# Will this change to a Trainium2 kernel pass its check?

The kernel runs 3 model parts in a row (vith, minicpm2, bitnet) on the 8 cores of one Trainium2 chip. It is written with Tile and Bass and kept as a source tree under src/, which a build step joins into one file. The check builds it, runs it in the instruction-level simulator with the race detector on, and compares the outputs with a reference. The source before the change passes.

## The change

~~~diff
--- a/src/bitnet/plan.py
+++ b/src/bitnet/plan.py
@@ -16,13 +16,13 @@
     Load("b_wu", "bitnet_w_up", "(p k) n -> p k n"),
 ]
 def plan(a):
-    a.buf("b_kn", (P, PAIRS // 4, 4, c.HD), BF16, "v_qkv", "v_ffnB")
+    a.buf("b_kn", (P, PAIRS // 4, 4, c.HD), BF16, "v_qkv", "m_ffnA2")
     a.buf("b_kT", (P, PAIRS, PAST), BF16, "v_out", "b_attn")
     a.buf("b_vn", (PAST, PAIRS, c.HD), BF16, "m_qkvB", "b_attn")
     a.buf("b_wqkv", (P, c.TILES, Q_OWN + 2 * KV_OWN), BF16, "m_qkvA", "b_qkv")
-    a.buf("b_wo", (P, c.TILES, Q_OWN), BF16, "m_ffnB", "b_out")
+    a.buf("b_wo", (P, c.TILES, Q_OWN), BF16, "m_ffnA", "b_out")
     a.buf("b_wg", (P, c.TILES, FF_OWN), BF16, "m_ffnB", "b_ffn")
-    a.buf("b_wu", (P, c.TILES, FF_OWN), BF16, "b_out", "b_ffn", over="v_hidden")
+    a.buf("b_wu", (P, c.TILES, FF_OWN), BF16, "b_out", "b_ffn")
     a.buf("b_wd", (c.FF_P, CORES, c.FF_TILES, Q_OWN), BF16, "b_attn", "end")
     a.buf("b_rope", (P, P), BF16, "start", "b_attn")
     a.buf("b_gm", (c.T, Q_OWN), BF16, "start", "b_out")
--- a/src/common/down.py
+++ b/src/common/down.py
@@ -7,10 +7,9 @@
 def hidden(k, cfg, g, f):
     last = f == cfg.FF_TILES - 1
     return k.buf(f"{cfg.name}_last{g.name}")[:] if last else k.buf(f"{cfg.name}_hid{g.name}")[:, f, :]
-def partial(k, cfg, g, w, w_tile, part):
-    nc, tokens, hid = k.nc, g.tokens, [hidden(k, cfg, g, f) for f in range(cfg.FF_TILES)]
-    tiles = (*(k.buf(f"{cfg.name}_{n}{g.name}") for n in ("hid", "last")), w_tile, part)
-    for a in range(0, cfg.TILES, PAIR):
+def partial(k, name, moving, w, buffers, part):
+    nc, (rows, tokens), n = k.nc, moving[0].shape, part.shape[2]
+    for a in range(0, n, PAIR):
         bank, acc = k.banks.whole("mm", (P, PAIR, tokens))
         out = part[:, :, a : a + PAIR, :].rearrange("p s m t -> p m s t")
         moved = acc.rearrange("p m (s t) -> p m s t", s=CORES)
@@ -18,14 +17,18 @@
             groups = []
             for m in range(PAIR):
                 cols = slice((a + m) * P, (a + m + 1) * P)
-                groups.append((acc[:, m, :], [(w[: cfg.FF_P, f, cols], hid[f]) for f in range(cfg.FF_TILES)]))
+                groups.append((acc[:, m, :], [(w[:rows, i, cols], x) for i, x in enumerate(moving)]))
             if not a:
                 return accumulate_last(nc, groups)
             return [accumulate(nc, *g) for g in groups][-1]
         def move(on_dve):
             return nc.vector.tensor_copy(out, moved) if on_dve else nc.scalar.copy(out, moved)
-        k.pipeline.step("down", (bank, *tiles), fill, move)
+        k.pipeline.step(name, (bank, *buffers, part), fill, move)
         yield
+def project(k, cfg, g, w, w_tile, part):
+    moving = [hidden(k, cfg, g, f) for f in range(cfg.FF_TILES)]
+    buffers = [k.buf(f"{cfg.name}_{n}{g.name}") for n in ("hid", "last")]
+    yield from partial(k, "down", moving, w, (*buffers, w_tile), part)
 def folded(k, recv):
     tiles, mine = recv.shape[2], recv.shape[3]
     acc = k.bank("ac", (P, tiles, mine))
--- a/src/common/softmax.py
+++ b/src/common/softmax.py
@@ -21,7 +21,7 @@
         k.nc.tensor.transpose(ps[:, b, :], it.p[:, b * P : (b + 1) * P], k.buf("ident")[:])
     it.pT = k.scratch((P, 4, P), BF16, "pT", 2)
     k.copy(it.pT[:, : it.blocks, :], ps)
-def attend(k, cfg, chunks, blocks_of, scores, values, out_of, done):
+def attend(k, cfg, chunks, blocks_of, scores, values, out_of, done=lambda t: None):
     heads = cfg.HEADS
     items = [Item(t, h, blocks_of(t)) for t in chunks for h in range(heads)]
     rows = {t: Rows(k, cfg, out_of(t)) for t in chunks}
--- a/src/minicpm2/attention.py
+++ b/src/minicpm2/attention.py
@@ -1,6 +1,5 @@
 from src.common import softmax
-from src.common.dims import CORES, P
-from src.common.exchange import box, scatter_mix
+from src.common.dims import P
 from src.minicpm2.config import C as c
 def query(k, h):
     rows = slice(c.HD, P) if h == 1 else slice(0, c.HD)
@@ -15,9 +14,5 @@
         nc.tensor.matmul(ps[:, here], lhsT=k.buf("ident")[:], rhs=k.buf("causal")[:], start=False, stop=True)
     def out_of(t):
         return mix[:, t - g.first, :].rearrange("p (h e) -> p h e", h=c.HEADS)
-    def done(t):
-        if t == g.range[-1]:
-            out = box(k, f"{g.name}1", CORES, c.COLS)[: g.mine]
-            scatter_mix(k, out, mix[:])
-    yield from softmax.attend(k, c, g.range, lambda t: t + 1, scores, lambda it, b: k.buf("m_v")[:, b, :], out_of, done)
+    yield from softmax.attend(k, c, g.range, lambda t: t + 1, scores, lambda it, b: k.buf("m_v")[:, b, :], out_of)
 
--- a/src/minicpm2/config.py
+++ b/src/minicpm2/config.py
@@ -3,4 +3,5 @@
 TURNED = 32
 Q, K = C.COLS, C.HD
 IN_TILES = 10
+MIX_P, MIX_TILES = 96, Q // 96
 
--- a/src/minicpm2/ffn.py
+++ b/src/minicpm2/ffn.py
@@ -26,7 +26,7 @@
         yield
 def run(k, g):
     yield from up(k, g)
-    yield from down.partial(k, c, g, k.buf("m_wdown"), k.buf("m_wdown"), k.buf("m_part"))
+    yield from down.project(k, c, g, k.buf("m_wdown"), k.buf("m_wdown"), k.buf("m_part"))
 def send(k, g):
     scatter_tiles(k, arrived(k, g), k.buf("m_part")[:])
 def arrived(k, g):
--- a/src/minicpm2/out_proj.py
+++ b/src/minicpm2/out_proj.py
@@ -1,10 +1,25 @@
-from src.common import norms, residual, vectors
-from src.common.dims import CORES
-from src.common.exchange import box, tiles
+from src.common import down, norms, vectors
+from src.common.dims import BF16, CORES, P
+from src.common.exchange import box, scatter_tiles, tiles
+from src.common.residual import add_scaled
 from src.minicpm2.config import C as c
+from src.minicpm2.config import MIX_P, MIX_TILES
+def turn(k, g):
+    mix, out = k.buf(f"m_mix{g.name}"), k.buf(f"m_mixT{g.name}")
+    ps = k.bank("tr", (MIX_P, MIX_TILES, g.tokens), BF16)
+    for t in range(g.chunks):
+        for i in range(MIX_TILES):
+            k.nc.tensor.transpose(ps[:, i, t * P : (t + 1) * P], mix[:, t, i * MIX_P : (i + 1) * MIX_P], k.buf("ident")[:])
+    k.copy(out[:], ps)
 def project(k, g):
-    mix = box(k, f"{g.name}1", c.D)[: g.mine]
-    yield from residual.project(k, c, mix, [k.buf("m_wo0"), k.buf("m_wo1")], k.buf(f"m_mixT{g.name}"), k.buf(f"m_x{g.name}")[:], k.buf(f"m_x1{g.name}")[:])
+    turn(k, g)
+    yield
+    mixT, w, part = k.buf(f"m_mixT{g.name}"), k.buf("m_wo"), k.buf("m_sum")
+    yield from down.partial(k, "out", [mixT[:, i, :] for i in range(MIX_TILES)], w, (mixT, w), part)
+    scatter_tiles(k, box(k, f"{g.name}1", CORES, c.TILES, g.mine), part[:])
+def finish(k, g):
+    acc = down.folded(k, box(k, f"{g.name}1", CORES, c.TILES, g.mine))
+    add_scaled(k, k.buf(f"m_x1{g.name}")[:], acc, c.Y_SCALE, k.buf(f"m_x{g.name}")[:])
 def normalize(k, g):
     x1, h2 = k.buf(f"m_x1{g.name}")[:], k.buf(f"m_h2{g.name}")[:]
     k.nc.vector.tensor_mul(h2, x1, norms.over_tokens(vectors.cols(k, "minicpm2_g_m"), g.mine))
--- a/src/minicpm2/plan.py
+++ b/src/minicpm2/plan.py
@@ -3,16 +3,17 @@
 from src.common.groups import GROUPS
 from src.common.stream import Load
 from src.minicpm2.config import C as c
-from src.minicpm2.config import K, Q, TURNED
+from src.minicpm2.config import K, MIX_P, MIX_TILES, Q, TURNED
 ALL = ("core_a", "core_b", "hbm")
 SHARDS = {f"minicpm2_{n}": (None, ALL) for n in ("w_q", "w_k", "w_v", "w_gate", "w_up")}
-SHARDS["minicpm2_w_down"] = (ALL, None)
+SHARDS |= {f"minicpm2_{n}": (ALL, None) for n in ("w_o", "w_down")}
 VECTORS = [("minicpm2_g_a", c.TILES, P), ("minicpm2_g_m", c.TILES, P)]
 LOADS = [
     Load("m_wqkv", "minicpm2_w_q", cols=(0, Q)),
     Load("m_wqkv", "minicpm2_w_k", cols=(Q, Q + K)),
     Load("m_wqkv", "minicpm2_w_v", cols=(Q + K, Q + 2 * K)),
 ]
+OUT_LOADS = [Load("m_wo", "minicpm2_w_o", p=MIX_P)]
 DOWN_LOADS = [Load("m_wdown", "minicpm2_w_down", p=c.FF_P)]
 PHASES = {"A": ("v_ffnB", "m_qkvA", "m_qkvB", "m_ffnA", "m_ffnB"), "B": ("m_qkvA", "m_qkvB", "m_ffnA2", "b_attn", "b_out")}
 def plan(a):
@@ -21,9 +22,9 @@
     a.buf("m_perm", (P, P), BF16, "start", "m_qkvB")
     a.buf("m_sign", (P, 3), F32, "start", "v_attn")
     a.buf("m_wqkv", (P, c.TILES, Q + 2 * K), BF16, "v_qkv", "m_qkvB")
-    for half in range(2):
-        a.buf(f"m_wo{half}", (P, c.TILES // 2, c.D), BF16, "v_out", "m_ffnA2")
-    a.buf("m_wgu", (P, 2, c.TILES, c.FF_TILES * c.FF_P), BF16, "m_qkvA", "b_attn", over="v_hidden")
+    a.buf("m_wo", (MIX_P, MIX_TILES, c.D), BF16, "v_qkv", "m_ffnA2")
+    a.buf("m_sum", (P, CORES, c.TILES, GROUPS[0].mine), BF16, "m_qkvB", "m_ffnA2")
+    a.buf("m_wgu", (P, 2, c.TILES, c.FF_TILES * c.FF_P), BF16, "v_out", "b_attn")
     a.buf("m_wdown", (c.FF_P, c.FF_TILES, c.D), BF16, "v_ffnA", "b_out")
     a.buf("m_qA", (P, c.T), BF16, "m_qkvA", "m_qkvB")
     a.buf("m_qB", (c.HD, c.T), BF16, "m_qkvA", "m_qkvB")
@@ -35,16 +36,12 @@
         a.buf(f"m_x{g.name}", (P, c.TILES, n), BF16, arrive, "m_ffnA2")
         a.buf(f"m_h{g.name}", (P, c.TILES, n), BF16, arrive, attn)
         a.buf(f"m_mix{g.name}", (P, g.chunks, c.COLS), BF16, attn, out)
-        a.buf(f"m_mixT{g.name}", (P, c.TILES, n), BF16, out, out)
+        a.buf(f"m_mixT{g.name}", (MIX_P, MIX_TILES, g.tokens), BF16, out, out)
         a.buf(f"m_x1{g.name}", (P, c.TILES, n), F32, out, leave)
         a.buf(f"m_h2{g.name}", (P, c.TILES, n), BF16, out, ffn)
         down.plan(a, c, g, *{"A": ("m_ffnA", "m_ffnA"), "B": ("m_ffnB2", "b_out")}[g.name])
         a.buf(f"m_y{g.name}", (P, c.TILES, n), BF16, leave, "b_ffn")
         a.buf(f"m_rows{g.name}", (n, c.D + (1024 if g is GROUPS[0] else 0)), BF16, leave, "b_ffn")
-def load_out(k, stream, half):
-    tile, n = k.buf(f"m_wo{half}"), c.TILES // 2
-    src = k.ins["minicpm2_w_o"].rearrange("(p k) n -> p k n", p=P)[:, half * n : (half + 1) * n, :]
-    stream.fill(tile, [(tile[:], src)])
 def load_hidden(k, stream):
     tile = k.buf("m_wgu")
     copies = [(tile[:, i], k.ins[n].rearrange("(k p) n -> p k n", p=P)) for i, n in enumerate(("minicpm2_w_gate", "minicpm2_w_up"))]
--- a/src/schedule.py
+++ b/src/schedule.py
@@ -78,33 +78,29 @@
 WINDOWS = [
     900, *[430] * 7,
     *[350] * 3, *[300] * 4,
-    *[350] * 4, *[350] * 5, *[400] * 7,
+    *[400] * 3, *[280] * 4, *[250] * 7,
     500, 400, 400, 400, 700, 700, *[400] * 4, *[400] * 6, 0,
 ]
 def load_later(k, stream):
     issue = lambda loads: lambda: stream.issue(loads)
-    out = lambda half: lambda: m_plan.load_out(k, stream, half)
     hidden, values, down = (lambda f=f: f(k, stream) for f in (m_plan.load_hidden, b_cache.load_values, b_plan.load_down))
-    first, b = (out(0), out(1), hidden, issue(m_plan.DOWN_LOADS)), b_plan.LOADS
+    first, b = (hidden, issue(m_plan.DOWN_LOADS)), b_plan.LOADS
     stream.later(WINDOWS, *first, issue(b[:3]), values, issue(b[3:4]), issue(b[4:5]), issue(b[5:]), down)
 def vith_middle(k, stream):
     b_cache.load_keys(k, stream)
-    stream.issue(m_plan.LOADS)
+    stream.issue(m_plan.LOADS + m_plan.OUT_LOADS)
     load_later(k, stream)
-    run(v_attention.run(k))
+    run(weave(v_attention.run(k), *spread(v_ffn.fold_bias(k), 1)))
     stream.window()
     run(v_out_proj.project(k, A))
     run(weave(v_out_proj.normalize(k, A), *spread(v_out_proj.project(k, B), 1)))
     k.keys = b_cache.turn_keys(k)
-    fill = chain(call(v_ffn.fold_bias, k), limit(k.keys, 5))
-    run(weave(v_out_proj.normalize(k, B), *spread(fill, 1, times=3, count=2)))
-    keep_warm(k, 2)
+    run(weave(v_out_proj.normalize(k, B), *spread(limit(k.keys, 5), 1, times=3, count=2)))
 def vith_to_minicpm2(k, stream):
     scale = m_qkv.scale_weights(k)
     run(weave(v_ffn.run(k, A), *spread(stream.windows(7), 2), *spread(scale, 1, times=6, count=2)))
     first = chain(call(v_handover.finish, k, A), m_norm_in.run(k, A))
     run(weave(v_ffn.run(k, B), (5, first, 2), (6, first, 1), (7, first, 0)))
-    run(k.keys)
     run(weave(m_qkv.heads(k, A), *spread(stream.windows(3), 3)))
     v_handover.finish(k, B)
     second = m_norm_in.run(k, B)
@@ -112,16 +108,20 @@
     loads = stream.windows(4)
     run(weave(m_attention.run(k, A), (1, second, 1), (2, second, 0), *spread(loads, 4)))
 def minicpm2(k, stream):
-    project, norms = m_out_proj.project(k, A), m_out_proj.normalize(k, A)
-    project = weave(project, *spread(stream.windows(4), 1))
-    run(weave(m_qkv.heads(k, B), (2, chain(project, limit(norms, 1)), 0), (3, norms, 1), (4, norms, 0)))
-    ffn = m_ffn.run(k, A)
-    run(weave(m_attention.run(k, B), *spread(ffn, 3), *spread(stream.windows(5), 4)))
+    run(m_out_proj.project(k, A))
+    heads = weave(m_qkv.heads(k, B), *spread(stream.windows(3), 2))
+    run(limit(heads, 4))
+    norms, ffn = m_out_proj.normalize(k, A), m_ffn.run(k, A)
+    m_out_proj.finish(k, A)
+    run(limit(norms, 1), weave(heads, (1, norms, 0)))
+    run(weave(m_attention.run(k, B), *spread(ffn, 3), *spread(stream.windows(4), 5)))
+    run(limit(ffn, 2), m_out_proj.project(k, B))
     run(weave(ffn, *spread(stream.windows(7), 1)))
     m_ffn.send(k, A)
-    run(m_out_proj.project(k, B))
+    m_out_proj.finish(k, B)
     rows = chain(*(v_handover.turn_rows(k, g) for g in (A, B)))
     run(weave(m_out_proj.normalize(k, B), *spread(rows, 1, times=2, count=2)))
+    run(k.keys)
     run(b_norm_in.run(k))
 def minicpm2_to_bitnet(k, stream):
     ffn = m_ffn.run(k, B)
--- a/src/vith/ffn.py
+++ b/src/vith/ffn.py
@@ -12,6 +12,7 @@
     acc = k.bank("st", (P, n))
     for f in range(n):
         accumulate(nc, acc[:, f : f + 1], [(w[:, i, f * P : (f + 1) * P], b[:, i : i + 1]) for i in range(c.TILES)])
+        yield
     nc.vector.tensor_add(k.buf("v_bup")[:], acc, vectors.cols(k, "vith_b_up"))
 def up(k, g):
     nc, h = k.nc, box(k, f"{g.name}0", CORES, c.TILES, g.mine)
@@ -29,6 +30,6 @@
 def run(k, g):
     part = k.buf("v_part")
     yield from up(k, g)
-    yield from down.partial(k, c, g, plan.w_down(k), k.buf("v_hidden"), part)
+    yield from down.project(k, c, g, plan.w_down(k), k.buf("v_hidden"), part)
     scatter_tiles(k, box(k, f"{g.name}1", CORES, c.TILES, g.mine), part[:])
 
~~~

## Review

The diff rewrites lifetimes in the plan files and the order of steps in src/schedule.py. Which order of steps surrounds the changed functions there?

~~~text
$ cat -n src/schedule.py | sed -n '76,155p'
76	    small = chain(*(call(v_norm_in.turn_own_rows, k, g) for g in (A, B)), m_rope.make(k), call(b_rope.make, k))
77	    run(weave(v_qkv.run(k, B), *spread(small, 2)))
78	WINDOWS = [
79	    900, *[430] * 7,
80	    *[350] * 3, *[300] * 4,
81	    *[350] * 4, *[350] * 5, *[400] * 7,
82	    500, 400, 400, 400, 700, 700, *[400] * 4, *[400] * 6, 0,
83	]
84	def load_later(k, stream):
85	    issue = lambda loads: lambda: stream.issue(loads)
86	    out = lambda half: lambda: m_plan.load_out(k, stream, half)
87	    hidden, values, down = (lambda f=f: f(k, stream) for f in (m_plan.load_hidden, b_cache.load_values, b_plan.load_down))
88	    first, b = (out(0), out(1), hidden, issue(m_plan.DOWN_LOADS)), b_plan.LOADS
89	    stream.later(WINDOWS, *first, issue(b[:3]), values, issue(b[3:4]), issue(b[4:5]), issue(b[5:]), down)
90	def vith_middle(k, stream):
91	    b_cache.load_keys(k, stream)
92	    stream.issue(m_plan.LOADS)
93	    load_later(k, stream)
94	    run(v_attention.run(k))
95	    stream.window()
96	    run(v_out_proj.project(k, A))
97	    run(weave(v_out_proj.normalize(k, A), *spread(v_out_proj.project(k, B), 1)))
98	    k.keys = b_cache.turn_keys(k)
99	    fill = chain(call(v_ffn.fold_bias, k), limit(k.keys, 5))
100	    run(weave(v_out_proj.normalize(k, B), *spread(fill, 1, times=3, count=2)))
101	    keep_warm(k, 2)
102	def vith_to_minicpm2(k, stream):
103	    scale = m_qkv.scale_weights(k)
104	    run(weave(v_ffn.run(k, A), *spread(stream.windows(7), 2), *spread(scale, 1, times=6, count=2)))
105	    first = chain(call(v_handover.finish, k, A), m_norm_in.run(k, A))
106	    run(weave(v_ffn.run(k, B), (5, first, 2), (6, first, 1), (7, first, 0)))
107	    run(k.keys)
108	    run(weave(m_qkv.heads(k, A), *spread(stream.windows(3), 3)))
109	    v_handover.finish(k, B)
110	    second = m_norm_in.run(k, B)
111	    run(limit(second, 1))
112	    loads = stream.windows(4)
113	    run(weave(m_attention.run(k, A), (1, second, 1), (2, second, 0), *spread(loads, 4)))
114	def minicpm2(k, stream):
115	    project, norms = m_out_proj.project(k, A), m_out_proj.normalize(k, A)
116	    project = weave(project, *spread(stream.windows(4), 1))
117	    run(weave(m_qkv.heads(k, B), (2, chain(project, limit(norms, 1)), 0), (3, norms, 1), (4, norms, 0)))
118	    ffn = m_ffn.run(k, A)
119	    run(weave(m_attention.run(k, B), *spread(ffn, 3), *spread(stream.windows(5), 4)))
120	    run(weave(ffn, *spread(stream.windows(7), 1)))
121	    m_ffn.send(k, A)
122	    run(m_out_proj.project(k, B))
123	    rows = chain(*(v_handover.turn_rows(k, g) for g in (A, B)))
124	    run(weave(m_out_proj.normalize(k, B), *spread(rows, 1, times=2, count=2)))
125	    run(b_norm_in.run(k))
126	def minicpm2_to_bitnet(k, stream):
127	    ffn = m_ffn.run(k, B)
128	    run(m_handover.turn_rows(k, A))
129	    b_norm_in.send_rows(k)
130	    v_handover.send_rows(k)
131	    run(b_qkv.scale_weights(k), limit(ffn, 1), stream.windows(1))
132	    b_norm_in.in_order(k)
133	    b_qkv.run(k)
134	    b_qkv.send(k)
135	    run(weave(limit(ffn, 3), *spread(stream.windows(3), 1)))
136	    b_attention.turn_heads(k)
137	    gpsimd_behind(k, k.buf("b_cols")[:, 0, :])
138	    m_handover.send_rows(k, A)
139	    run(weave(b_attention.attend(k), *spread(stream.windows(2), 1)))
140	    b_attention.send(k)
141	    v_handover.store(k)
142	    m_handover.store(k, A)
143	    run(weave(limit(ffn, 4), *spread(stream.windows(4), 1)))
144	    b_out_proj.project(k)
145	    b_out_proj.send(k)
146	    run(weave(ffn, *spread(stream.windows(6), 1)))
147	    m_ffn.send(k, B)
148	def bitnet(k, stream):
149	    b_out_proj.turn(k)
150	    run(stream.windows(1))
151	    b_out_proj.inverse_rms(k)
152	    b_ffn.up(k)
153	    b_ffn.send(k)
154	    m_handover.finish(k, B)
155	    run(m_handover.turn_rows(k, B))
~~~

Lines 107 and 125 of src/schedule.py show where run(k.keys) stood and where it moves, but these lines do not define where phase names begin or end. The diff calls a.buf with first and last phases and drops over=. How does the arena place buffers, and does the end phase count as live?

~~~text
$ cat -n src/common/arena.py | sed -n '1,80p'
1	import random
2	from dataclasses import dataclass
3	from src.common.dims import P, size
4	LIMIT = 184 * 1024
5	GRAIN = 64
6	ORDERS = 600
7	@dataclass
8	class Buffer:
9	    name: str
10	    shape: tuple
11	    dtype: object
12	    first: int
13	    last: int
14	    over: str = ""
15	    offset: int = -1
16	    held: int = -1
17	    @property
18	    def bytes(self):
19	        n = size(self.dtype)
20	        for d in self.shape[1:]:
21	            n *= d
22	        return -(-n // GRAIN) * GRAIN
23	    def meets(self, other):
24	        return self.first <= max(other.last, other.held) and other.first <= max(self.last, self.held)
25	def fit(order):
26	    done, offsets = [], {}
27	    for b in order:
28	        at = 0
29	        for o in sorted((o for o in done if o.meets(b)), key=lambda o: offsets[o.name]):
30	            if offsets[o.name] - at >= b.bytes:
31	                break
32	            at = max(at, offsets[o.name] + o.bytes)
33	        offsets[b.name] = at
34	        done.append(b)
35	    return offsets
36	class Arena:
37	    def __init__(self, stages):
38	        self.at = {s: i for i, s in enumerate(stages)}
39	        self.buffers, self.tiles, self.pool = {}, {}, None
40	    def buf(self, name, shape, dtype, first, last, over=""):
41	        assert name not in self.buffers and shape[0] <= P, name
42	        b = self.buffers[name] = Buffer(name, tuple(shape), dtype, self.at[first], self.at[last], over)
43	        if over:
44	            base = self.buffers[over]
45	            assert max(base.last, base.held) < b.first and b.bytes <= base.bytes, name
46	            base.held = b.last
47	    def solve(self):
48	        rng, best = random.Random(1), None
49	        for n in range(ORDERS):
50	            noise = {b.name: 1 + (0.6 * rng.random() if n else 0) for b in self.buffers.values()}
51	            order = sorted((b for b in self.buffers.values() if not b.over), key=lambda b: (-b.bytes * noise[b.name], b.first, b.name))
52	            offsets = fit(order)
53	            peak = max(offsets[b.name] + b.bytes for b in order)
54	            if best is None or peak < best[0]:
55	                best = (peak, offsets)
56	            if peak <= LIMIT:
57	                break
58	        self.peak = best[0]
59	        assert self.peak <= LIMIT, f"SBUF plan needs {self.peak} bytes"
60	        for b in self.buffers.values():
61	            b.offset = best[1][b.over or b.name]
62	    def open(self, pool):
63	        self.pool = pool
64	    def tile(self, name):
65	        if name not in self.tiles:
66	            b = self.buffers[name]
67	            self.tiles[name] = self.pool.tile(list(b.shape), b.dtype, name=name, tag=name, offset=b.offset)
68	        return self.tiles[name]
~~~

The arena lets buffers share bytes only when their inclusive stage ranges are disjoint, and tile() allocates at first use (src/common/arena.py lines 23-35 and 64-68). So a use outside the declared range is the hazard. Which m_ buffers are declared, with which ranges, and where is the stage list?

~~~text
$ grep -rnE 'a\.buf\(|STAGES|stages|Arena|"m_ffnA2"' src
src/main.py:5:from src.common.arena import Arena
src/main.py:13:    arena = Arena(schedule.PHASES)
src/minicpm2/plan.py:17:PHASES = {"A": ("v_ffnB", "m_qkvA", "m_qkvB", "m_ffnA", "m_ffnB"), "B": ("m_qkvA", "m_qkvB", "m_ffnA2", "b_attn", "b_out")}
src/minicpm2/plan.py:19:    a.buf("m_cs_rows", (P, 2, CHUNKS, TURNED), BF16, "start", "v_attn")
src/minicpm2/plan.py:20:    a.buf("m_cs", (P, 2, 2, c.T), BF16, "start", "m_qkvB")
src/minicpm2/plan.py:21:    a.buf("m_perm", (P, P), BF16, "start", "m_qkvB")
src/minicpm2/plan.py:22:    a.buf("m_sign", (P, 3), F32, "start", "v_attn")
src/minicpm2/plan.py:23:    a.buf("m_wqkv", (P, c.TILES, Q + 2 * K), BF16, "v_qkv", "m_qkvB")
src/minicpm2/plan.py:25:        a.buf(f"m_wo{half}", (P, c.TILES // 2, c.D), BF16, "v_out", "m_ffnA2")
src/minicpm2/plan.py:26:    a.buf("m_wgu", (P, 2, c.TILES, c.FF_TILES * c.FF_P), BF16, "m_qkvA", "b_attn", over="v_hidden")
src/minicpm2/plan.py:27:    a.buf("m_wdown", (c.FF_P, c.FF_TILES, c.D), BF16, "v_ffnA", "b_out")
src/minicpm2/plan.py:28:    a.buf("m_qA", (P, c.T), BF16, "m_qkvA", "m_qkvB")
src/minicpm2/plan.py:29:    a.buf("m_qB", (c.HD, c.T), BF16, "m_qkvA", "m_qkvB")
src/minicpm2/plan.py:30:    a.buf("m_kk", (P, c.T), BF16, "m_qkvA", "m_qkvB")
src/minicpm2/plan.py:31:    a.buf("m_v", (P, CHUNKS, c.HD), BF16, "m_qkvA", "m_qkvB")
src/minicpm2/plan.py:32:    a.buf("m_part", (P, CORES, c.TILES, GROUPS[0].mine), BF16, "m_ffnA", "b_out")
src/minicpm2/plan.py:35:        a.buf(f"m_x{g.name}", (P, c.TILES, n), BF16, arrive, "m_ffnA2")
src/minicpm2/plan.py:36:        a.buf(f"m_h{g.name}", (P, c.TILES, n), BF16, arrive, attn)
src/minicpm2/plan.py:37:        a.buf(f"m_mix{g.name}", (P, g.chunks, c.COLS), BF16, attn, out)
src/minicpm2/plan.py:38:        a.buf(f"m_mixT{g.name}", (P, c.TILES, n), BF16, out, out)
src/minicpm2/plan.py:39:        a.buf(f"m_x1{g.name}", (P, c.TILES, n), F32, out, leave)
src/minicpm2/plan.py:40:        a.buf(f"m_h2{g.name}", (P, c.TILES, n), BF16, out, ffn)
src/minicpm2/plan.py:42:        a.buf(f"m_y{g.name}", (P, c.TILES, n), BF16, leave, "b_ffn")
src/minicpm2/plan.py:43:        a.buf(f"m_rows{g.name}", (n, c.D + (1024 if g is GROUPS[0] else 0)), BF16, leave, "b_ffn")
src/schedule.py:36:    "m_qkvA", "m_qkvB", "m_ffnA", "m_ffnA2", "m_ffnB", "m_ffnB2", "b_qkv", "b_attn", "b_out", "b_ffn", "end",
src/common/down.py:5:    arena.buf(f"{cfg.name}_hid{g.name}", (cfg.FF_P, cfg.FF_TILES - 1, g.tokens), BF16, first, last)
src/common/down.py:6:    arena.buf(f"{cfg.name}_last{g.name}", (cfg.FF_P, g.tokens), BF16, first, last)
src/common/arena.py:36:class Arena:
src/common/arena.py:37:    def __init__(self, stages):
src/common/arena.py:38:        self.at = {s: i for i, s in enumerate(stages)}
src/common/weave.py:1:def run(*stages):
src/common/weave.py:2:    for s in stages:
src/common/weave.py:5:def chain(*stages):
src/common/weave.py:6:    for s in stages:
src/common/consts.py:5:    arena.buf("ident", (P, P), BF16, first, last)
src/common/consts.py:6:    arena.buf("ident32", (P, P), F32, first, last)
src/common/consts.py:7:    arena.buf("ones", (P, P), BF16, first, last)
src/common/consts.py:8:    arena.buf("ones32", (P, P), F32, first, last)
src/common/consts.py:9:    arena.buf("power", (P, P), F32, first, last)
src/common/consts.py:10:    arena.buf("warm", (P, 512), BF16, first, last)
(94 lines in all)
~~~

The grep showed src/schedule.py line 36 of the stage list and the m_ ranges, but cut the rest of its 94 lines. The diff starts b_wo at m_ffnA and extends b_kn to m_ffnA2, and moves windows. How are phases and weave steps written ahead of line 76?

~~~text
$ cat -n src/schedule.py | sed -n '1,76p'
1	from src.bitnet import attention as b_attention
2	from src.bitnet import cache as b_cache
3	from src.bitnet import ffn as b_ffn
4	from src.bitnet import norm_in as b_norm_in
5	from src.bitnet import out_proj as b_out_proj
6	from src.bitnet import plan as b_plan
7	from src.bitnet import qkv as b_qkv
8	from src.bitnet import rope as b_rope
9	from src.common import consts, vectors
10	from src.common.exchange import Wire
11	from src.common.groups import A, B
12	from src.common.matmul import keep_warm
13	from src.common.order import gpsimd_behind
14	from src.common.pipeline import Pipeline
15	from src.common.stream import Stream
16	from src.common.weave import call, chain, limit, run, spread, weave
17	from src.minicpm2 import attention as m_attention
18	from src.minicpm2 import ffn as m_ffn
19	from src.minicpm2 import handover as m_handover
20	from src.minicpm2 import norm_in as m_norm_in
21	from src.minicpm2 import out_proj as m_out_proj
22	from src.minicpm2 import plan as m_plan
23	from src.minicpm2 import qkv as m_qkv
24	from src.minicpm2 import rope as m_rope
25	from src.minicpm2.config import C as M
26	from src.vith import attention as v_attention
27	from src.vith import ffn as v_ffn
28	from src.vith import handover as v_handover
29	from src.vith import norm_in as v_norm_in
30	from src.vith import out_proj as v_out_proj
31	from src.vith import plan as v_plan
32	from src.vith import qkv as v_qkv
33	from src.vith.config import C as V
34	PHASES = [
35	    "start", "v_qkv", "v_attn", "v_out", "v_ffnA", "v_ffnB",
36	    "m_qkvA", "m_qkvB", "m_ffnA", "m_ffnA2", "m_ffnB", "m_ffnB2", "b_qkv", "b_attn", "b_out", "b_ffn", "end",
37	]
38	DRAM = {"y0": (V.T, V.D), "y1": (M.T, M.D)}
39	SENDS = 25
40	def program(k, stack):
41	    stream, k.pipeline = Stream(k), Pipeline(k)
42	    vith_start(k, stream)
43	    k.wire = Wire(k, stack, SENDS, DRAM)
44	    vith_middle(k, stream)
45	    vith_to_minicpm2(k, stream)
46	    minicpm2(k, stream)
47	    minicpm2_to_bitnet(k, stream)
48	    bitnet(k, stream)
49	def vith_start(k, stream):
50	    pid = k.nc.gpsimd.partition_id()
51	    v_norm_in.load(k)
52	    v_norm_in.load_gains(k)
53	    stream.issue(v_plan.QKV_LOADS)
54	    v_norm_in.load_bias(k)
55	    vectors.load(k)
56	    m_rope.load(k)
57	    b_rope.load(k)
58	    b_out_proj.load_gain(k)
59	    stream.issue(v_plan.LOADS)
60	    v_plan.load_hidden(k, stream)
61	    consts.make(k)
62	    v_norm_in.load_own_rows(k, pid)
63	    stats = [v_norm_in.statistics(k, t) for t in A.range]
64	    for t, (low, r) in zip(A.range, stats):
65	        v_norm_in.apply(k, t, low, r)
66	    stats = [v_norm_in.statistics(k, t) for t in B.range[:1]]
67	    keep_warm(k, 12)
68	    v_norm_in.prepare(k)
69	    run(v_norm_in.turn(k, A, 1))
70	    stats += [v_norm_in.statistics(k, t) for t in B.range[1:]]
71	    for t, (low, r) in zip(B.range, stats):
72	        v_norm_in.apply(k, t, low, r)
73	    vectors.turn(k)
74	    v_qkv.prepare(k)
75	    run(weave(v_qkv.run(k, A), *spread(v_norm_in.turn(k, B, 0), 3, count=3)))
76	    small = chain(*(call(v_norm_in.turn_own_rows, k, g) for g in (A, B)), m_rope.make(k), call(b_rope.make, k))
~~~

The diff calls stream.issue, stream.later, stream.window and stream.windows, and imports Load from src/common/stream.py. How does a window choose which tile's DMA to issue, and at which program position is the tile first allocated?

~~~text
$ cat -n src/common/stream.py | sed -n '1,80p'
1	from dataclasses import dataclass
2	from src.common.dims import P, size
3	RING = 8
4	FULL = (RING, 512 * 1024)
5	WINDOW = (6, 160 * 1024)
6	@dataclass
7	class Load:
8	    buf: str
9	    src: str
10	    layout: str = "(k p) n -> p k n"
11	    p: int = P
12	    cols: tuple = ()
13	class Stream:
14	    def __init__(self, k):
15	        self.k, self.n, self.at = k, 0, 0
16	        self.depth, self.piece = FULL
17	        self.sems = [k.tc.alloc_semaphore(f"stream{i}") for i in range(RING)]
18	        self.gate, self.open = k.tc.alloc_semaphore("gate"), 0
19	        self.todo, self.sizes, self.left = [], None, 0
20	    def later(self, kbs, *loads):
21	        self.depth, self.piece = WINDOW
22	        self.todo, self.sizes, self.next = list(loads), [kb * 1024 for kb in kbs], 0
23	        self.left = self.sizes[0]
24	    def window(self, n=1):
25	        for _ in range(n):
26	            with self.k.tc.tile_critical(name=f"window{self.open}", done={}):
27	                self.k.nc.tensor.nop().then_inc(self.gate, 1)
28	            self.open += 1
29	        while self.todo and self.next < self.open:
30	            self.todo.pop(0)()
31	    def windows(self, times):
32	        for _ in range(times):
33	            self.window()
34	            yield
35	    def fill(self, tile, copies):
36	        pieces = [(self._window_of(d), d, s) for dst, src in copies for d, s in split(dst, src, self.piece)]
37	        sync, self.n, opened = self.k.nc.sync, self.n + 1, 0
38	        sems = [self.sems[(self.at + i) % self.depth] for i in range(min(self.depth, len(pieces)))]
39	        self.at += len(pieces)
40	        done = {(s, 16 * len(range(j, len(pieces), self.depth))): [tile[:]] for j, s in enumerate(sems)}
41	        with self.k.tc.tile_critical(name=f"load{self.n}", done=done):
42	            for i, (window, dst, src) in enumerate(pieces):
43	                sem, turn = sems[i % self.depth], i // self.depth
44	                if turn:
45	                    sync.wait_ge(sem, 16 * turn)
46	                if window > opened:
47	                    sync.wait_ge(self.gate, window)
48	                    opened = window
49	                sync.dma_start(out=dst, in_=src).then_inc(sem, 16)
50	    def _window_of(self, dst):
51	        if self.sizes is None:
52	            return 0
53	        while self.left <= 0 and self.next + 1 < len(self.sizes):
54	            self.next += 1
55	            self.left += self.sizes[self.next]
56	        self.left -= total(dst)
57	        return self.next + 1
58	    def issue(self, loads):
59	        for buf in dict.fromkeys(load.buf for load in loads):
60	            tile, copies = self.k.buf(buf), []
61	            for load in (x for x in loads if x.buf == buf):
62	                src = self.k.ins[load.src].rearrange(load.layout, p=load.p)
63	                a, b = load.cols or (0, src.shape[2])
64	                copies.append((tile[: load.p, :, a:b], src))
65	            self.fill(tile, copies)
66	def total(v):
67	    n = size(v.dtype)
68	    for d in v.shape:
69	        n *= d
70	    return n
71	def split(dst, src, most):
72	    k, n = dst.shape[1], -(-total(dst) // most)
73	    step = max(1, k // n)
74	    whole = [(dst[:, i : min(i + step, k)], src[:, i : min(i + step, k)]) for i in range(0, k, step)]
75	    parts = -(-n // k)
76	    if parts == 1 or len(dst.shape) != 3:
77	        return whole
78	    wide = -(-dst.shape[2] // parts)
79	    return [(d[:, :, a : a + wide], s[:, :, a : a + wide]) for d, s in whole for a in range(0, dst.shape[2], wide)]
80	def burst(k, name, tile, copies, engine):
~~~

Windows gate the pieces of each load queued by stream.later on sync (src/common/stream.py lines 42-57) and a fill is emitted where its turn in todo comes; line 27 opens the gate on the tensor engine. The hazard is a consumer ahead of its gate. Which dimensions, bitnet buffer ranges and load lists decide this?

~~~text
$ grep -rnE 'a\.buf\(|^[A-Z_, ]+ = |^C = |Load\(|def load_|weave|    (D|T|FF|HD|HEADS|COLS|TILES|FF_P|FF_TILES)\b' src/bitnet
src/bitnet/config.py:3:C = Layer("bitnet", T=96, D=2560, HEADS=20, HD=128, FF_P=128, FF_TILES=4, EPS=1e-6, SCALE=0.088388348)
src/bitnet/config.py:4:IN_TILES = 12
src/bitnet/config.py:5:KV = 5
src/bitnet/config.py:6:GROUP = C.HEADS // KV
src/bitnet/config.py:7:SEQ = C.T // CORES
src/bitnet/config.py:8:PAST = 128
src/bitnet/config.py:9:PAIRS = SEQ * KV
src/bitnet/config.py:10:Q_OWN, KV_OWN = C.D // CORES, KV * C.HD // CORES
src/bitnet/config.py:11:FF_OWN = 3456 // CORES
src/bitnet/config.py:12:FF_LAST = FF_OWN - 3 * C.FF_P
src/bitnet/config.py:13:SENDERS = C.T // 16
src/bitnet/rope.py:4:HALF = c.HD // 2
src/bitnet/plan.py:5:ALL = ("core_a", "core_b", "hbm")
src/bitnet/plan.py:6:SHARDS = {f"bitnet_{n}": (None, ALL) for n in ("w_q", "w_k", "w_v", "w_o", "w_gate", "w_up", "w_down")}
src/bitnet/plan.py:9:VECTORS = [("bitnet_g_a", c.TILES, P)]
src/bitnet/plan.py:10:LOADS = [
src/bitnet/plan.py:11:    Load("b_wqkv", "bitnet_w_q", cols=(0, Q_OWN)),
src/bitnet/plan.py:12:    Load("b_wqkv", "bitnet_w_k", cols=(Q_OWN, Q_OWN + KV_OWN)),
src/bitnet/plan.py:13:    Load("b_wqkv", "bitnet_w_v", cols=(Q_OWN + KV_OWN, Q_OWN + 2 * KV_OWN)),
src/bitnet/plan.py:14:    Load("b_wo", "bitnet_w_o"),
src/bitnet/plan.py:15:    Load("b_wg", "bitnet_w_gate", "(p k) n -> p k n"),
src/bitnet/plan.py:16:    Load("b_wu", "bitnet_w_up", "(p k) n -> p k n"),
src/bitnet/plan.py:19:    a.buf("b_kn", (P, PAIRS // 4, 4, c.HD), BF16, "v_qkv", "v_ffnB")
src/bitnet/plan.py:20:    a.buf("b_kT", (P, PAIRS, PAST), BF16, "v_out", "b_attn")
src/bitnet/plan.py:21:    a.buf("b_vn", (PAST, PAIRS, c.HD), BF16, "m_qkvB", "b_attn")
src/bitnet/plan.py:22:    a.buf("b_wqkv", (P, c.TILES, Q_OWN + 2 * KV_OWN), BF16, "m_qkvA", "b_qkv")
src/bitnet/plan.py:23:    a.buf("b_wo", (P, c.TILES, Q_OWN), BF16, "m_ffnB", "b_out")
src/bitnet/plan.py:24:    a.buf("b_wg", (P, c.TILES, FF_OWN), BF16, "m_ffnB", "b_ffn")
src/bitnet/plan.py:25:    a.buf("b_wu", (P, c.TILES, FF_OWN), BF16, "b_out", "b_ffn", over="v_hidden")
src/bitnet/plan.py:26:    a.buf("b_wd", (c.FF_P, CORES, c.FF_TILES, Q_OWN), BF16, "b_attn", "end")
src/bitnet/plan.py:27:    a.buf("b_rope", (P, P), BF16, "start", "b_attn")
src/bitnet/plan.py:28:    a.buf("b_gm", (c.T, Q_OWN), BF16, "start", "b_out")
src/bitnet/plan.py:29:    a.buf("b_rms", (P, c.T), F32, "b_out", "b_ffn")
src/bitnet/plan.py:30:    a.buf("b_rms_diag", (c.T, c.T), F32, "b_out", "b_ffn")
src/bitnet/plan.py:31:    a.buf("b_cs_row", (2, P), BF16, "start", "v_attn")
src/bitnet/plan.py:32:    a.buf("b_cs", (P, 2), F32, "start", "v_attn")
src/bitnet/plan.py:33:    a.buf("b_h", (P, IN_TILES, OWN), BF16, "m_ffnB", "b_qkv")
src/bitnet/plan.py:34:    a.buf("b_hT", (P, IN_TILES, c.T), BF16, "m_ffnB", "b_qkv")
src/bitnet/plan.py:35:    a.buf("b_qkv", (c.T, Q_OWN + 2 * KV_OWN), BF16, "m_ffnB", "b_attn")
src/bitnet/plan.py:36:    a.buf("b_cols", (P, c.HEADS + 2 * KV, SEQ), BF16, "b_attn", "b_attn")
(57 lines in all)
~~~

The diff reads c.TILES, c.D and FF_P from config objects and GROUPS from src/common/groups.py, and drops over=v_hidden. Which values do the dimension names take?

~~~text
$ grep -rnE '^(C|P|CORES|GROUPS|A|B|CHUNKS|PAIR|BANKS?)\b.*=|def (TILES|FF_TILES|FF_P|COLS|mine|tokens|chunks|range)|^def (weave|spread|limit|buf|load_hidden|w_down)|^    (D|T|FF|HD|HEADS|COLS|TILES|FF_P|FF_TILES|tokens|mine|first)\b|a\.buf\("v_|^    return .*//|\bConfig\(|Group\(|Model\(' src
src/minicpm2/config.py:2:C = Layer("minicpm2", T=512, D=1536, HEADS=3, HD=64, FF_P=120, FF_TILES=4, EPS=1e-6, SCALE=0.125, Y_SCALE=0.194)
src/minicpm2/plan.py:48:def load_hidden(k, stream):
src/schedule.py:88:    first, b = (out(0), out(1), hidden, issue(m_plan.DOWN_LOADS)), b_plan.LOADS
src/schedule.py:105:    first = chain(call(v_handover.finish, k, A), m_norm_in.run(k, A))
src/common/down.py:3:PAIR = 2
src/common/transpose.py:3:    tokens = rows.shape[0]
src/common/layer.py:5:    T: int
src/common/layer.py:6:    D: int
src/common/layer.py:7:    HEADS: int
src/common/layer.py:8:    HD: int
src/common/layer.py:9:    FF_P: int
src/common/layer.py:10:    FF_TILES: int
src/common/layer.py:15:    def TILES(self):
src/common/layer.py:18:    def COLS(self):
src/common/arena.py:12:    first: int
src/common/groups.py:6:    first: int
src/common/groups.py:9:    def tokens(self):
src/common/groups.py:12:    def mine(self):
src/common/groups.py:18:    def range(self):
src/common/groups.py:20:A, B = Group("A", 0, 2), Group("B", 2, 2)
src/common/groups.py:21:GROUPS = (A, B)
src/common/dims.py:2:P = 128
src/common/dims.py:3:CORES = 8
src/common/dims.py:10:CHUNKS = 4
src/common/weave.py:11:def limit(steps, n):
src/common/weave.py:16:def weave(main, *script):
src/common/weave.py:28:def spread(steps, first, every=1, times=100, count=1):
src/vith/config.py:2:C = Layer("vith", T=512, D=1280, HEADS=2, HD=80, FF_P=128, FF_TILES=5, EPS=1e-6, SCALE=0.111803399)
src/vith/plan.py:28:    a.buf("v_x", (P, CHUNKS, c.D), BF16, "start", "v_qkv")
src/vith/plan.py:29:    a.buf("v_h", (P, CHUNKS, c.D), BF16, "start", "v_qkv")
src/vith/plan.py:30:    a.buf("v_hT", (P, c.TILES, c.T), BF16, "start", "v_qkv")
src/vith/plan.py:31:    a.buf("v_gb", (P, 2, c.TILES), BF16, "start", "v_qkv")
src/vith/plan.py:32:    a.buf("v_gb32", (P, 2, c.TILES), F32, "start", "v_qkv")
src/vith/plan.py:33:    a.buf("v_bq", (P, c.HEADS), F32, "start", "v_qkv")
src/vith/plan.py:34:    a.buf("v_bup", (P, c.FF_TILES), F32, "v_qkv", "v_ffnB")
src/vith/plan.py:35:    a.buf("v_bv", (1, c.COLS), BF16, "start", "v_qkv")
src/vith/plan.py:38:    a.buf("v_wo", (P, c.TILES, c.D), BF16, "start", "v_out")
src/vith/plan.py:39:    a.buf("v_hidden", (P, 2, c.FF_TILES * c.D), BF16, "start", "v_ffnB")
src/vith/plan.py:40:    a.buf("v_qT", (c.HD, c.HEADS, c.T), BF16, "v_qkv", "v_attn")
src/vith/plan.py:41:    a.buf("v_kT", (c.HD, c.HEADS, c.T), BF16, "v_qkv", "v_attn")
(47 lines in all)
~~~

src/minicpm2/config.py line 2 gives four up tiles and T 512. Other hazards are m_v and m_qA under b_wo, and the A1 and B1 boxes. Which planners enter buffers into the arena's placement?

~~~text
$ grep -rnE '(a|arena)\.buf\((f"(\{|v)|"v_|"b_(cols|[aefimopsuxy]|qkv|row|h2)|[^"f])|\.plan\(|"ones|first, last\):|for .* in .*(GROUPS|range)\(?.*:$' src
src/main.py:14:    consts.plan(arena, schedule.PHASES[0], schedule.PHASES[-1])
src/main.py:15:    vectors.plan(arena, schedule.PHASES[0], schedule.PHASES[-1])
src/main.py:17:    exchange.plan(arena, schedule.PHASES[0], schedule.PHASES[-1])
src/main.py:18:    v_plan.plan(arena)
src/main.py:19:    m_plan.plan(arena)
src/main.py:20:    b_plan.plan(arena)
src/minicpm2/rope.py:14:    for b in range(4):
src/minicpm2/rope.py:20:    for i in range(2):
src/minicpm2/rope.py:24:        for t in range(CHUNKS):
src/minicpm2/rope.py:26:        for tile in range(2):
src/minicpm2/rope.py:32:    for i in range(2):
src/minicpm2/plan.py:24:    for half in range(2):
src/minicpm2/plan.py:33:    for g in GROUPS:
src/minicpm2/plan.py:41:        down.plan(a, c, g, *{"A": ("m_ffnA", "m_ffnA"), "B": ("m_ffnB2", "b_out")}[g.name])
src/minicpm2/ffn.py:10:    for f in range(c.FF_TILES):
src/minicpm2/qkv.py:12:    for m in range(c.TILES):
src/minicpm2/qkv.py:39:    for t in range(g.chunks):
src/schedule.py:64:    for t, (low, r) in zip(A.range, stats):
src/schedule.py:71:    for t, (low, r) in zip(B.range, stats):
src/common/down.py:4:def plan(arena, cfg, g, first, last):
src/common/down.py:5:    arena.buf(f"{cfg.name}_hid{g.name}", (cfg.FF_P, cfg.FF_TILES - 1, g.tokens), BF16, first, last)
src/common/down.py:6:    arena.buf(f"{cfg.name}_last{g.name}", (cfg.FF_P, g.tokens), BF16, first, last)
src/common/down.py:13:    for a in range(0, cfg.TILES, PAIR):
src/common/down.py:19:            for m in range(PAIR):
src/common/transpose.py:5:    for a in range(0, n, step):
src/common/transpose.py:8:        for i in range(m):
src/common/transpose.py:14:    for a in range(0, n, 8):
src/common/transpose.py:17:        for i in range(m):
src/common/output.py:8:def store_rows(k, out, name, first, last):
src/common/arena.py:49:        for n in range(ORDERS):
src/common/stream.py:25:        for _ in range(n):
src/common/stream.py:32:        for _ in range(times):
src/common/weave.py:12:    for _ in range(n):
src/common/consts.py:4:def plan(arena, first, last):
src/common/consts.py:7:    arena.buf("ones", (P, P), BF16, first, last)
src/common/consts.py:8:    arena.buf("ones32", (P, P), F32, first, last)
src/common/consts.py:16:    nc.vector.memset(k.buf("ones")[:], 1.0)
src/common/consts.py:17:    nc.vector.memset(k.buf("ones32")[:], 1.0)
src/common/vectors.py:11:def plan(arena, first, last):
src/common/matmul.py:21:    for _ in range(n):
(107 lines in all)
~~~

The grep named main.py lines 14, 15 and 17-20 as planners but cut the vith list. By src/common/arena.py line 51 the sizes order first fit, so the positions of m_mixTB, m_hidA, m_xB, b_kn and b_wg need every large buffer. Which vith buffers share those stages?

~~~text
$ cat -n src/vith/plan.py | sed -n '20,75p'
20	    Load("v_wk", "vith_w_k", "(p k) n -> p k n"),
21	    Load("v_wq", "vith_w_q", "(p k) n -> p k n"),
22	    Load("v_wv", "vith_w_v", "(p k) n -> p k n"),
23	]
24	LOADS = [
25	    Load("v_wo", "vith_w_o", "(p k) n -> p k n"),
26	]
27	def plan(a):
28	    a.buf("v_x", (P, CHUNKS, c.D), BF16, "start", "v_qkv")
29	    a.buf("v_h", (P, CHUNKS, c.D), BF16, "start", "v_qkv")
30	    a.buf("v_hT", (P, c.TILES, c.T), BF16, "start", "v_qkv")
31	    a.buf("v_gb", (P, 2, c.TILES), BF16, "start", "v_qkv")
32	    a.buf("v_gb32", (P, 2, c.TILES), F32, "start", "v_qkv")
33	    a.buf("v_bq", (P, c.HEADS), F32, "start", "v_qkv")
34	    a.buf("v_bup", (P, c.FF_TILES), F32, "v_qkv", "v_ffnB")
35	    a.buf("v_bv", (1, c.COLS), BF16, "start", "v_qkv")
36	    for w in ("v_wq", "v_wk", "v_wv"):
37	        a.buf(w, (P, c.TILES, c.COLS), BF16, "start", "v_qkv")
38	    a.buf("v_wo", (P, c.TILES, c.D), BF16, "start", "v_out")
39	    a.buf("v_hidden", (P, 2, c.FF_TILES * c.D), BF16, "start", "v_ffnB")
40	    a.buf("v_qT", (c.HD, c.HEADS, c.T), BF16, "v_qkv", "v_attn")
41	    a.buf("v_kT", (c.HD, c.HEADS, c.T), BF16, "v_qkv", "v_attn")
42	    a.buf("v_v", (P, CHUNKS, c.COLS), BF16, "v_qkv", "v_attn")
43	    a.buf("v_part", (P, CORES, c.TILES, GROUPS[0].mine), BF16, "v_ffnA", "m_qkvA")
44	    for g in GROUPS:
45	        n, ffn, after = g.mine, f"v_ffn{g.name}", {"A": "v_ffnB", "B": "m_qkvA"}[g.name]
46	        a.buf(f"v_xs{g.name}", (n, c.D), BF16, "start", "v_attn")
47	        a.buf(f"v_x{g.name}", (P, c.TILES, n), F32, "start", "v_out")
48	        a.buf(f"v_mix{g.name}", (P, g.chunks, c.COLS), BF16, "v_attn", "v_out")
49	        a.buf(f"v_mixT{g.name}", (P, c.TILES, n), BF16, "v_out", "v_out")
50	        a.buf(f"v_x1{g.name}", (P, c.TILES, n), F32, "v_out", after)
51	        a.buf(f"v_h2{g.name}", (P, c.TILES, n), BF16, "v_out", ffn)
52	        down.plan(a, c, g, ffn, ffn)
53	        a.buf(f"v_rows{g.name}", (n, c.D), BF16, "m_ffnA2", "m_ffnB2")
54	def w_up(k):
55	    return k.buf("v_hidden")[:, 0, :].rearrange("p (k n) -> p k n", k=c.TILES)
56	def w_down(k):
57	    return k.buf("v_hidden")[:, 1, :].rearrange("p (k n) -> p k n", k=c.FF_TILES)
58	def load_hidden(k, stream):
59	    pairs = ((w_up(k), "vith_w_up"), (w_down(k), "vith_w_down"))
60	    stream.fill(k.buf("v_hidden"), [(w, k.ins[n].rearrange("(k p) n -> p k n", p=P)) for w, n in pairs])
~~~

For the same placement, src/main.py line 17 also plans the exchange tiles, whose sizes were not shown, and vectors and scratch pools use memory too. Which tiles does src/common/exchange.py plan for the A1 and B1 names in the diff?

~~~text
$ grep -rnE . src/common/exchange.py
1:from dataclasses import dataclass
2:from src.common.dims import BF16, F32, P, WORLD
3:BOXES = {
4:    "A0": (P, 3072),
5:    "A1": (P, 3840),
6:    "B0": (P, 3072),
7:    "B1": (P, 3072),
8:    "X": (P, 320),
9:}
10:SCALES = {"A": 0, "B": 32}
11:FLOATS = {"scales": (64, 256), "sums": (8, 96)}
12:def plan(arena, first, last):
13:    for name, (p, cols) in BOXES.items():
14:        arena.buf(f"box_{name}", (p, cols), BF16, first, last)
15:    for name, shape in FLOATS.items():
16:        arena.buf(f"box_{name}", shape, F32, first, last)
17:@dataclass
18:class Move:
19:    out: object
20:    src: object
21:    how: dict
22:def gather(out, src, pattern):
23:    return Move(out, src, dict(repeat=pattern))
24:def scatter(out, src, pattern):
25:    return Move(out, src, dict(rearrange=pattern))
26:class Wire:
27:    def __init__(self, k, stack, sends, dram):
28:        self.dram = {name: k.nc.dram_tensor(name, list(shape), BF16) for name, shape in dram.items()}
29:        boxes = [k.buf(f"box_{name}")[:] for name in (*BOXES, *FLOATS)]
30:        whole = [t[tuple(slice(None) for _ in t.shape)] for t in self.dram.values()]
31:        self.cc = stack.enter_context(k.tc.collective(replica_groups=WORLD, shared_outs=[*boxes, *whole], sems=sends))
32:        self.sems = list(self.cc.sems)
33:    def take(self):
34:        return self.sems.pop(0)
35:    def begin(self, *moves):
36:        return self._add((self.take(), 0, []), moves)
37:    def finish(self, begun, *moves):
38:        sem, total, outs = self._add(begun, moves)
39:        self.cc.wait_inc(sem, total, acquire=outs)
40:    def send(self, *moves):
(73 lines in all)
~~~

The open point is what Tile does when a tile is allocated over one that is still used later; src/common/arena.py line 67 passes offset to pool.tile. Which library lines handle an explicit offset, overlap and release?

~~~text
$ grep -rnE 'offset.*(overlap|releas)|overlap.*(tile|offset|slot|releas)|releas.*(overlap|wait|slot)|use.?after.?release|def tile\(' lib/concourse
(library or docs, not printed)
~~~

The grep pointed to lib/concourse/tile_autobufs.py line 3614, a report on a tile placed over a live one, and line 3791, allocation waits. Window sums leave b_wg ahead of b_kn's last use. When does Tile refuse such a placement rather than wait?

~~~text
$ cat -n lib/concourse/tile_autobufs.py | sed -n '3566,3640p'
(library or docs, not printed)
~~~

The lines read did not show which slots overlap here. Does the check stop on such a wait?

## Verdict

1. The change shrinks the streamed loads, reorders steps and lets the arena place b_wu freely. Before, b_wu lay over v_hidden, where only m_wgu preceded it. src/common/arena.py lines 23-35 separate only declared stages.
2. Window totals: m_wgu 2880 KB, m_wdown 1440, b_wqkv 2400, b_vn 1920, b_wo 1600 make 10240. The last b_wo piece starts at 10080, in window 29 (9980 to 10230). Stream.window thus emits b_wg at window 29, though declared from m_ffnB. b_kn and m_xB, declared to m_ffnA2, are read afterwards.
3. b_wg ends at 12400; its last piece starts at 12292, in window 34 (11930 to 12630). b_wu is emitted inside b_attention.attend, though declared from b_out. Its bytes may be those of b_kT or b_vn, declared to b_attn.
4. Closed: consumers of m_wgu and b_wqkv stand behind their windows; box B1 holds 3072 columns, 8*12*32.
5. Open: the arena's random order was not solved, engine order inside Tile and the exchange slots were not read. The risk that weighs most is a slot whose release stands behind its new user, likely a cycle, so deadlock.

Forecast: deadlock.

## The check

~~~text
tile_stack_vith_minicpm2_bitnet.py: 49 modules, 1749 lines
E   concourse.bass_interp.DeadlockException: Deadlock detected!
E   Tile b_wu_3980 (needed by I-5671, InstRemoteWaitInc from src/common/stream.py:41) is waiting for a slot of tag 'b_wu' (without tag= or offset=, a tile's tag is its name) of pool 'arena' (bufs=1); live tiles on the bytes of that tag's free slots: m_wgu_910.
E   If tiles on the same bytes must be live at the same time, give one of them other bytes, for example with offset= or a larger ring window.
Core 0 deadlocked waiting for tile slot b_wu_3980 (space=SB, bytes=2211840, tag=Some("b_wu_arena_95")) in I-5671
(cores stuck: [0]; every core's waits and its program are in check.log)
1 failed
~~~

## Finding the cause

The deadlock is at the build: b_wu, filled from src/common/stream.py line 41, waits for bytes held by live m_wgu. Which accesses of m_wgu does m_ffn.run make, and how many steps does the up part yield for limit(ffn, 1), (3) and (4) in src/schedule.py?

~~~text
$ cat -n src/minicpm2/ffn.py | sed -n '1,36p'
1	from src.common import down, norms
2	from src.common.dims import ACT, ALU, CORES, F32, P
3	from src.common.exchange import box, scatter_tiles
4	from src.common.groups import by_owner
5	from src.common.matmul import accumulate
6	from src.minicpm2.config import C as c
7	def up(k, g):
8	    nc, h, w = k.nc, box(k, f"{g.name}0", CORES, c.TILES, g.mine), k.buf("m_wgu")
9	    both = k.scratch((P, g.tokens), F32, "norm_both", 2)
10	    for f in range(c.FF_TILES):
11	        cols = slice(f * c.FF_P, (f + 1) * c.FF_P)
12	        gate, rise = (k.bank("mm", (c.FF_P, g.tokens)) for _ in range(2))
13	        accumulate(nc, gate, [(w[:, 0, m, cols], by_owner(h, m)) for m in range(c.TILES)])
14	        if f == 0:
15	            r = norms.rows_of(k, g)
16	            nc.vector.scalar_tensor_tensor(both[:], r, 0.5, r, ALU.mult, ALU.mult)
17	        pair = k.scratch((P, 2, g.tokens), F32, "row32", 3)
18	        t, s = pair[: c.FF_P, 0, :], pair[: c.FF_P, 1, :]
19	        nc.vector.tensor_mul(t, gate, r[: c.FF_P, :])
20	        nc.scalar.activation(t, t, ACT.Tanh, scale=0.5)
21	        nc.vector.tensor_mul(s, gate, both[: c.FF_P, :])
22	        nc.vector.scalar_tensor_tensor(s, t, 1.0, s, ALU.add, ALU.mult)
23	        yield
24	        accumulate(nc, rise, [(w[:, 1, m, cols], by_owner(h, m)) for m in range(c.TILES)])
25	        nc.vector.tensor_mul(down.hidden(k, c, g, f), s, rise)
26	        yield
27	def run(k, g):
28	    yield from up(k, g)
29	    yield from down.project(k, c, g, k.buf("m_wdown"), k.buf("m_wdown"), k.buf("m_part"))
30	def send(k, g):
31	    scatter_tiles(k, arrived(k, g), k.buf("m_part")[:])
32	def arrived(k, g):
33	    return box(k, "A1", CORES, c.TILES, g.mine)
~~~

The message names m_wgu as the live tile and instruction I-5671 as the waiter. Which instructions do the other lines of check.log name behind the wait?

~~~text
$ grep -rnE 'm_wgu|I-5671|b_wu|waiting|stuck|blocked' check.log
3:Core 0, ins I-5672, InstNoOp from src/common/stream.py:41 deadlocked waiting for instruction I-5671, InstRemoteWaitInc from src/common/stream.py:41 to start in instruction I-5672
4:Core 0, ins I-3982, BassTileCriticalSection from src/common/stream.py:41 deadlocked waiting for instruction I-5671, InstRemoteWaitInc from src/common/stream.py:41 to start in instruction I-3982
5:Core 0, ins I-3982, BassTileCriticalSection from src/common/stream.py:41 deadlocked waiting for instruction I-5672, InstNoOp from src/common/stream.py:41 to start in instruction I-3982
6:Core 0, ins I-4022, InstRemoteWaitInc from src/common/stream.py:41 deadlocked waiting for instruction I-5671, InstRemoteWaitInc from src/common/stream.py:41 to complete in instruction I-4022
7:Core 0, ins I-4022, InstRemoteWaitInc from src/common/stream.py:41 deadlocked waiting for instruction I-3982, BassTileCriticalSection from src/common/stream.py:41 to start in instruction I-4022
8:Core 0, ins I-4023, InstRemoteWaitInc from src/common/stream.py:41 deadlocked waiting for instruction I-4022, InstRemoteWaitInc from src/common/stream.py:41 to complete in instruction I-4023
9:Core 0, ins I-4023, InstRemoteWaitInc from src/common/stream.py:41 deadlocked waiting for instruction I-3982, BassTileCriticalSection from src/common/stream.py:41 to start in instruction I-4023
10:Core 0, ins I-4024, InstRemoteWaitInc from src/common/stream.py:41 deadlocked waiting for instruction I-4023, InstRemoteWaitInc from src/common/stream.py:41 to complete in instruction I-4024
11:Core 0, ins I-4024, InstRemoteWaitInc from src/common/stream.py:41 deadlocked waiting for instruction I-3982, BassTileCriticalSection from src/common/stream.py:41 to start in instruction I-4024
12:Core 0, ins I-4025, InstRemoteWaitInc from src/common/stream.py:41 deadlocked waiting for instruction I-4024, InstRemoteWaitInc from src/common/stream.py:41 to complete in instruction I-4025
13:Core 0, ins I-4025, InstRemoteWaitInc from src/common/stream.py:41 deadlocked waiting for instruction I-3982, BassTileCriticalSection from src/common/stream.py:41 to start in instruction I-4025
14:Core 0, ins I-4026, InstRemoteWaitInc from src/common/stream.py:41 deadlocked waiting for instruction I-4025, InstRemoteWaitInc from src/common/stream.py:41 to complete in instruction I-4026
15:Core 0, ins I-4026, InstRemoteWaitInc from src/common/stream.py:41 deadlocked waiting for instruction I-3982, BassTileCriticalSection from src/common/stream.py:41 to start in instruction I-4026
16:Core 0, ins I-4027, InstRemoteWaitInc from src/common/stream.py:41 deadlocked waiting for instruction I-4026, InstRemoteWaitInc from src/common/stream.py:41 to complete in instruction I-4027
17:Core 0, ins I-4027, InstRemoteWaitInc from src/common/stream.py:41 deadlocked waiting for instruction I-3982, BassTileCriticalSection from src/common/stream.py:41 to start in instruction I-4027
[cut]
~~~

The order of windows and ffn steps depends on how the weave helpers advance, as called in src/schedule.py minicpm2_to_bitnet. When does a spread generator run, relative to the steps of the main one?

~~~text
$ cat -n src/common/weave.py | sed -n '1,40p'
1	def run(*stages):
2	    for s in stages:
3	        for _ in s:
4	            pass
5	def chain(*stages):
6	    for s in stages:
7	        yield from s
8	def call(f, *args):
9	    f(*args)
10	    yield
11	def limit(steps, n):
12	    for _ in range(n):
13	        if next(steps, "end") == "end":
14	            return
15	        yield
16	def weave(main, *script):
17	    at = {}
18	    for n, steps, count in script:
19	        at.setdefault(n, []).append((steps, count))
20	    n = 0
21	    for n, _ in enumerate(main, 1):
22	        for steps, count in at.pop(n, ()):
23	            yield from limit(steps, count or 10**6)
24	        yield
25	    for n in sorted(at):
26	        for steps, count in at[n]:
27	            yield from limit(steps, count or 10**6)
28	def spread(steps, first, every=1, times=100, count=1):
29	    return [(first + i * every, steps, count) for i in range(times)]
~~~

The lines showed that up yields 8 times and that weave runs one scripted window per step, so m_wgu outlives attend. This patch starts b_wu at b_attn. Does the arena still fit, and does the build then order all loads?

The message has b_wu wait at src/common/stream.py line 41 for bytes of live m_wgu. The change dropped over="v_hidden" and left b_wu at first stage b_out in src/bitnet/plan.py, while m_wgu ends at b_attn, so the arena may place b_wu over it. With the smaller queue, b_wg takes 10240 to 12400 KB; its last piece falls in window 34, so b_wu is emitted at window 34 in b_attention.attend. Before it, ffn B has made 1 + 3 steps, while up in src/minicpm2/ffn.py yields 8 times and still reads m_wgu in the limit(ffn, 4) after attention. The load waits for these reads. The stage declared for b_wu is one too late.

~~~diff
--- a/src/bitnet/plan.py
+++ b/src/bitnet/plan.py
@@ -22,7 +22,7 @@
     a.buf("b_wqkv", (P, c.TILES, Q_OWN + 2 * KV_OWN), BF16, "m_qkvA", "b_qkv")
     a.buf("b_wo", (P, c.TILES, Q_OWN), BF16, "m_ffnA", "b_out")
     a.buf("b_wg", (P, c.TILES, FF_OWN), BF16, "m_ffnB", "b_ffn")
-    a.buf("b_wu", (P, c.TILES, FF_OWN), BF16, "b_out", "b_ffn")
+    a.buf("b_wu", (P, c.TILES, FF_OWN), BF16, "b_attn", "b_ffn")
     a.buf("b_wd", (c.FF_P, CORES, c.FF_TILES, Q_OWN), BF16, "b_attn", "end")
     a.buf("b_rope", (P, P), BF16, "start", "b_attn")
     a.buf("b_gm", (c.T, Q_OWN), BF16, "start", "b_out")
~~~

The arena should give b_wu bytes apart from m_wgu, b_kT and b_vn, so its load should start at window 34 and the kernel likely passes. The open risks are the 184 KB limit and b_wg, emitted at window 29 ahead of its declared stage m_ffnB.

~~~text
tile_stack_vith_minicpm2_bitnet.py: 49 modules, 1749 lines
Relative error of output 0 in the simulator: 3.502e-03
Relative error of output 1 in the simulator: 8.248e-02
Relative error of output 2 in the simulator: 1.427e-01
E   AssertionError: relative error 8.247948e-02 > 2e-2 in output 1
E   assert 0.08247947729269671 < 0.02
1 failed
~~~

The arena fits and the loads are ordered; the kernel now runs, with output 1 off by 8.2e-02 while output 0 agrees. The new m_out_proj.finish passes c.Y_SCALE to add_scaled of src/common/residual.py, named in the diff. Which factor and operand order does it apply?

~~~text
$ cat -n src/common/residual.py | sed -n '1,45p'
1	from src.common import transpose
2	from src.common.dims import ALU, P
3	from src.common.matmul import accumulate
4	STEP = 3
5	def project(k, cfg, mix, weights, mixT, x, out):
6	    n_in = mix.shape[1] // P
7	    transpose.to_columns(k, mixT, mix, n_in, strided=True)
8	    yield
9	    w = [b[:, i, :] for b in weights for i in range(n_in // len(weights))]
10	    acc = k.bank("mm", (P, cfg.TILES, mix.shape[0]))
11	    for m in range(cfg.TILES):
12	        cols = slice(m * P, (m + 1) * P)
13	        accumulate(k.nc, acc[:, m, :], [(w[i][:, cols], mixT[:, i, :]) for i in range(n_in)])
14	        if m % STEP == STEP - 1:
15	            yield
16	    add_scaled(k, out, acc, cfg.Y_SCALE, x)
17	def add_scaled(k, out, y, scale, x):
18	    if scale == 1.0:
19	        k.nc.vector.tensor_add(out, y, x)
20	    else:
21	        k.nc.vector.scalar_tensor_tensor(out, y, scale, x, ALU.mult, ALU.add)
~~~

The same error may come from the partial sums of the diff. How does src/common/down.py build partial, folded and the layout of part, and does the fold keep the owner order and the full sum over eight cores?

~~~text
$ cat -n src/common/down.py | sed -n '1,60p'
1	from src.common.dims import BF16, CORES, P
2	from src.common.matmul import accumulate, accumulate_last, fold
3	PAIR = 2
4	def plan(arena, cfg, g, first, last):
5	    arena.buf(f"{cfg.name}_hid{g.name}", (cfg.FF_P, cfg.FF_TILES - 1, g.tokens), BF16, first, last)
6	    arena.buf(f"{cfg.name}_last{g.name}", (cfg.FF_P, g.tokens), BF16, first, last)
7	def hidden(k, cfg, g, f):
8	    last = f == cfg.FF_TILES - 1
9	    return k.buf(f"{cfg.name}_last{g.name}")[:] if last else k.buf(f"{cfg.name}_hid{g.name}")[:, f, :]
10	def partial(k, name, moving, w, buffers, part):
11	    nc, (rows, tokens), n = k.nc, moving[0].shape, part.shape[2]
12	    for a in range(0, n, PAIR):
13	        bank, acc = k.banks.whole("mm", (P, PAIR, tokens))
14	        out = part[:, :, a : a + PAIR, :].rearrange("p s m t -> p m s t")
15	        moved = acc.rearrange("p m (s t) -> p m s t", s=CORES)
16	        def fill():
17	            groups = []
18	            for m in range(PAIR):
19	                cols = slice((a + m) * P, (a + m + 1) * P)
20	                groups.append((acc[:, m, :], [(w[:rows, i, cols], x) for i, x in enumerate(moving)]))
21	            if not a:
22	                return accumulate_last(nc, groups)
23	            return [accumulate(nc, *g) for g in groups][-1]
24	        def move(on_dve):
25	            return nc.vector.tensor_copy(out, moved) if on_dve else nc.scalar.copy(out, moved)
26	        k.pipeline.step(name, (bank, *buffers, part), fill, move)
27	        yield
28	def project(k, cfg, g, w, w_tile, part):
29	    moving = [hidden(k, cfg, g, f) for f in range(cfg.FF_TILES)]
30	    buffers = [k.buf(f"{cfg.name}_{n}{g.name}") for n in ("hid", "last")]
31	    yield from partial(k, "down", moving, w, (*buffers, w_tile), part)
32	def folded(k, recv):
33	    tiles, mine = recv.shape[2], recv.shape[3]
34	    acc = k.bank("ac", (P, tiles, mine))
35	    fold(k.nc, acc.rearrange("p m t -> p (m t)"), k.buf("ident")[:], [recv[:, r, :, :].rearrange("p m t -> p (m t)") for r in range(CORES)])
36	    return acc
~~~

The scatter of m_sum, the box views and Wire also bear on output 1. How do box and scatter_tiles in src/common/exchange.py map part to the boxes?

~~~text
$ cat -n src/common/exchange.py | sed -n '26,82p'
26	class Wire:
27	    def __init__(self, k, stack, sends, dram):
28	        self.dram = {name: k.nc.dram_tensor(name, list(shape), BF16) for name, shape in dram.items()}
29	        boxes = [k.buf(f"box_{name}")[:] for name in (*BOXES, *FLOATS)]
30	        whole = [t[tuple(slice(None) for _ in t.shape)] for t in self.dram.values()]
31	        self.cc = stack.enter_context(k.tc.collective(replica_groups=WORLD, shared_outs=[*boxes, *whole], sems=sends))
32	        self.sems = list(self.cc.sems)
33	    def take(self):
34	        return self.sems.pop(0)
35	    def begin(self, *moves):
36	        return self._add((self.take(), 0, []), moves)
37	    def finish(self, begun, *moves):
38	        sem, total, outs = self._add(begun, moves)
39	        self.cc.wait_inc(sem, total, acquire=outs)
40	    def send(self, *moves):
41	        self.finish(self.begin(*moves))
42	    def _add(self, begun, moves):
43	        sem, total, outs = begun
44	        for m in moves:
45	            total += self.cc.remote_dma_broadcast_einops(m.out, m.src, remote_sem=sem, **m.how)
46	        return sem, total, [*outs, *(m.out for m in moves)]
47	    @property
48	    def sent(self):
49	        return self.cc.last_trigger
50	def box(k, name, *dims):
51	    n, letters = 1, "abcd"[: len(dims)]
52	    for d in dims:
53	        n *= d
54	    v = k.buf(f"box_{name}")[:, :n]
55	    if len(dims) == 1:
56	        return v
57	    sizes = dict(zip(letters[:-1], dims))
58	    return v.rearrange(f"p ({' '.join(letters)}) -> p {' '.join(letters)}", **sizes)
59	def tiles(out, src):
60	    flat = src.rearrange("p m t -> p (m t)")
61	    return gather(out.rearrange("p r m t -> p r (m t)"), flat, "R p f -> S p R f")
62	def scale_row(k, group, n):
63	    at = SCALES[group]
64	    return k.buf("box_scales")[at : at + 1, : n * 8].rearrange("p (r m) -> p r m", m=n)
65	def scales(k, group, row):
66	    return gather(scale_row(k, group, row.shape[1]), row, "R p n -> S p R n")
67	def sums(k, row):
68	    return gather(k.buf("box_sums")[:], row, "R p n -> S (R p) n")
69	def scatter_tiles(k, out, src):
70	    flat = lambda t: t.rearrange("p r m t -> p r (m t)")
71	    k.wire.send(scatter(flat(out), flat(src), "R p S f -> S p R f"))
72	def scatter_mix(k, out, src):
73	    k.wire.send(scatter(out, src, "R (S j) t n -> S (t j) R n"))
~~~

These lines keep scale and fold alike, but src/common/down.py line 15 splits columns by owner first, while scatter_mix line 73 splits each chunk's partitions by owner and then by chunk. Which token order does by_owner give, and does it match the columns of turn?

~~~text
$ cat -n src/common/groups.py | sed -n '1,50p'
1	from dataclasses import dataclass
2	from src.common.dims import CORES, OWN, P
3	@dataclass(frozen=True)
4	class Group:
5	    name: str
6	    first: int
7	    chunks: int
8	    @property
9	    def tokens(self):
10	        return self.chunks * P
11	    @property
12	    def mine(self):
13	        return self.chunks * OWN
14	    @property
15	    def cols(self):
16	        return slice(self.first * P, self.first * P + self.tokens)
17	    @property
18	    def range(self):
19	        return range(self.first, self.first + self.chunks)
20	A, B = Group("A", 0, 2), Group("B", 2, 2)
21	GROUPS = (A, B)
22	def group_of(t):
23	    return next(g for g in GROUPS if t in g.range)
24	def in_order(gathered, i, g):
25	    return gathered[:, :, i, :].rearrange("p r (t j) -> p t r j", t=g.chunks)
26	def by_owner(gathered, i):
27	    return gathered[:, :, i, :]
28	assert CORES * OWN == P
~~~

The users of that order also count: the qkv step, the ffn and the copy helper. Which lines call by_owner or in_order, and which copy forms with rearranged views stand in src/ already?

~~~text
$ grep -rnE 'by_owner|by_chunk|in_order|def copy|\.copy\(' src
src/minicpm2/ffn.py:4:from src.common.groups import by_owner
src/minicpm2/ffn.py:13:        accumulate(nc, gate, [(w[:, 0, m, cols], by_owner(h, m)) for m in range(c.TILES)])
src/minicpm2/ffn.py:24:        accumulate(nc, rise, [(w[:, 1, m, cols], by_owner(h, m)) for m in range(c.TILES)])
src/minicpm2/out_proj.py:13:    k.copy(out[:], ps)
src/minicpm2/qkv.py:4:from src.common.groups import in_order
src/minicpm2/qkv.py:16:    return in_order(box(k, f"{g.name}0", CORES, n, g.mine), m % n, g)
src/minicpm2/qkv.py:31:    nc.scalar.copy(kk[lo, g.cols], kk[hi, g.cols])
src/minicpm2/qkv.py:41:    nc.scalar.copy(k.buf("m_v")[:, g.first : g.first + g.chunks, :], ps)
src/schedule.py:132:    b_norm_in.in_order(k)
src/common/down.py:25:            return nc.vector.tensor_copy(out, moved) if on_dve else nc.scalar.copy(out, moved)
src/common/transpose.py:11:        k.copy(out[:, a : a + m, :], ps)
src/common/transpose.py:19:        k.copy(out[:, a * P : (a + m) * P], ps)
src/common/groups.py:24:def in_order(gathered, i, g):
src/common/groups.py:26:def by_owner(gathered, i):
src/common/softmax.py:23:    k.copy(it.pT[:, : it.blocks, :], ps)
src/common/norms.py:50:    k.nc.scalar.copy(rows[:], out)
src/common/kernel.py:14:    def copy(self, out, in_):
src/common/kernel.py:19:            self.nc.scalar.copy(out, in_)
src/vith/ffn.py:4:from src.common.groups import by_owner
src/vith/ffn.py:23:        accumulate(nc, acc, [(w_up[:, i, cols], by_owner(h, i)) for i in range(c.TILES)])
src/vith/qkv.py:24:    nc.scalar.copy(k.buf("v_v")[:, g.first : g.first + g.chunks, :], acc)
src/bitnet/norm_in.py:26:def in_order(k):
src/bitnet/norm_in.py:31:    k.nc.scalar.copy(out[:, half:], src[:, half:])
src/bitnet/attention.py:21:    nc.scalar.copy(turned[:, c.HEADS :, :], qk[:, c.HEADS :, :])
src/bitnet/ffn.py:44:    k.nc.scalar.copy(every[:, 0, :], k.buf("b_y2")[:])
src/bitnet/cache.py:20:        k.copy(out, ps.rearrange("e i (a c) -> e i a c", a=RUN))
src/bitnet/out_proj.py:15:    nc.scalar.copy(out[:, half:], src[:, half:])
src/bitnet/out_proj.py:31:        k.copy(cols[:, a : a + step, :], ps)
src/bitnet/out_proj.py:41:    k.nc.scalar.copy(k.buf("b_rms")[:], out)
~~~

by_owner keeps columns as owner, chunk, row, and in_order turns them to chunk, owner, row for attention; the turned mix columns stay in the latter order while partial splits by owner first. This patch permutes the copy. Do outputs 1 and 2 then agree with the reference?

With the deadlock gone, the message gives 8.2e-02 in output 1, while output 0 agrees. The old scatter_mix in src/common/exchange.py line 73 gave owner S its 16 rows of each chunk, in order (t j). The new turn in src/minicpm2/out_proj.py copies the transposes unpermuted, so columns of m_mixT run chunk, owner, row. partial in src/common/down.py line 15 splits these columns as (s t), owner first, and scatter_tiles sends 32 consecutive ones to each core. In groups.py, in_order reorders gathered boxes from owner first to chunk first for attention, so the inverse is missing. finish in the changed src/minicpm2/out_proj.py thus adds projections of other tokens to m_x; output 2 is likely wrong as a result.

~~~diff
--- a/src/minicpm2/out_proj.py
+++ b/src/minicpm2/out_proj.py
@@ -10,7 +10,9 @@
     for t in range(g.chunks):
         for i in range(MIX_TILES):
             k.nc.tensor.transpose(ps[:, i, t * P : (t + 1) * P], mix[:, t, i * MIX_P : (i + 1) * MIX_P], k.buf("ident")[:])
-    k.copy(out[:], ps)
+    owned = out[:].rearrange("p i (s t j) -> p i s t j", s=CORES, t=g.chunks)
+    for t in range(g.chunks):
+        k.copy(owned[:, :, :, t, :], ps[:, :, t * P : (t + 1) * P].rearrange("p i (s j) -> p i s j", s=CORES))
 def project(k, g):
     turn(k, g)
     yield
~~~

Each chunk's columns land in owner order, so each core receives the sums for its own 32 tokens; outputs 1 and 2 should fall below the 2e-2 limit and the check likely passes. The copies have four dimensions, as in src/common/down.py.

~~~text
tile_stack_vith_minicpm2_bitnet.py: 49 modules, 1751 lines
Relative error of output 0 in the simulator: 3.502e-03
Relative error of output 1 in the simulator: 3.964e-03
Relative error of output 2 in the simulator: 6.576e-03
1 passed
~~~

The fix was run again with one part left out at a time (lines of the changed kernel):
- src/bitnet/plan.py:25: needed; without it: E   concourse.bass_interp.DeadlockException: Deadlock detected!
- src/minicpm2/out_proj.py:13: needed; without it: E   AssertionError: relative error 8.247948e-02 > 2e-2 in output 1

## Why

Two faults made the change fail. In src/bitnet/plan.py b_wu started at b_out while m_wgu ended at b_attn, so the arena could give them the same bytes. The fill of b_wu came at window 34, woven into b_attention.attend, ahead of ffn B's last reads of m_wgu; the build's message names both tiles. Starting b_wu at b_attn ended the deadlock. Next, turn in src/minicpm2/out_proj.py left the columns of m_mixT chunk first, though partial splits them by owner; permuting the copy passed. Leaving out either edit failed again. No run isolates the shorter queue from the moved windows.

The deadlock verdict held. The first patch was forecast to pass, but it left the column order wrong.

The runs failed with b_wu filled ahead of m_wgu's last reads on shared bytes, or with chunk-first columns split by owner; the versions with neither passed.

Read before the verdict: src/schedule.py:76-155, src/common/arena.py:1-80, src/schedule.py:1-76, src/common/stream.py:1-80, src/vith/plan.py:20-75, lib/concourse/tile_autobufs.py:3566-3640.
